# Will this change to a Trainium2 kernel pass its check?

The kernel runs 3 model parts in a row (ditl, santa, persimmon) on the 8 cores of one Trainium2 chip. It is written with Tile and Bass and kept as a source tree under src/, which a build step joins into one file. The check builds it, runs it in the instruction-level simulator with the race detector on, and compares the outputs with a reference. The source before the change passes.

## The change

~~~diff
--- a/src/ditl/attention.py
+++ b/src/ditl/attention.py
@@ -5,26 +5,29 @@
 def unit(env, m, g, h):
     nc, c, index = env.nc, env.consts, 2 * g + h
     lo, free = 64 * h, 64 - 64 * h
-    queries = slice(g * 512, (g + 1) * 512)
+    queries = m.q[:, h, g].rearrange("p r i -> p (r i)")
+    keys = m.k[:, h].rearrange("p r t -> p (r t)")
     def score(i):
         def f(pair):
-            q = m.q[lo : lo + 64, h, (4 * g + i) * 128 : (4 * g + i + 1) * 128]
+            q = queries[lo : lo + 64, i * 128 : (i + 1) * 128]
             for b in range(2):
-                last = nc.tensor.matmul(pair[:, b, :], q, m.k[lo : lo + 64, h, b * 512 : (b + 1) * 512], start=True, stop=True)
+                last = nc.tensor.matmul(pair[:, b, :], q, keys[lo : lo + 64, b * 512 : (b + 1) * 512], start=True, stop=True)
             return last, pair.rearrange("p b f -> p (b f)"), m.mw[:, index, free + i : free + i + 1]
         return f
     def key(j):
         def f(bank):
-            last = nc.tensor.matmul(bank, m.k[:, h, j * 128 : (j + 1) * 128], m.q[:, h, queries], start=True, stop=True)
+            last = nc.tensor.matmul(bank, keys[:, j * 128 : (j + 1) * 128], queries, start=True, stop=True)
             return last, bank, m.pt[:, index % 2, j, :]
         return f
     def turn(t):
         return nc.tensor.transpose(t, m.mw[:, index, :], c.ident[:])
     def shift(t):
-        out = m.q[free : free + 64, h, queries].rearrange("p (b f) -> p b f", b=4)
+        out = queries[free : free + 64].rearrange("p (b f) -> p b f", b=4)
         src = t[free : free + 64].unsqueeze(1).broadcast_to([64, 4, 128])
         return nc.vector.tensor_tensor(out=out, in0=src, in1=c.blocks[free : free + 64], op=MUL)
     def weigh(j, bank):
+        if index + j == 0:
+            env.stream.go(nc.tensor)
         for i in range(4):
             last = nc.tensor.matmul(bank[:, 65 * i : 65 * i + 65], m.pt[:, index % 2, j, i * 128 : (i + 1) * 128], m.v[:, j, h, :],
                                     start=j == 0 and i == 0, stop=j == 7, skip_group_check=True)
--- a/src/ditl/layer.py
+++ b/src/ditl/layer.py
@@ -5,13 +5,13 @@
 from src.santa import weights as santa_weights
 def start(env):
     nc, m = env.nc, env.ditl
+    weights.mod(env)
+    mod.load(env, m)
     for i, (p, n, rows) in enumerate(tokens.own_rows(env.ins["ditl_x"], env.pid)):
         (nc.sync, nc.scalar)[i % 2].dma_start(out=m.x[p : p + n, :], in_=rows)
-    mod.load(env, m)
-    weights.mod(env)
-    weights.qkv(env)
+    weights.q(env, (0,))
     pack = columns.Pack(m.rows)
-    for name in ("b_q", "b_k", "b_v", "b_up"):
+    for name in ("b_q", "b_k", "b_up"):
         pack.load(nc.scalar, name, env.ins["ditl_" + name])
     qkv.load(env, m)
     out.load(env, m)
@@ -19,29 +19,42 @@
 def run(env):
     nc, tc = env.nc, env.tc
     m = env.ditl = env.arena.table("a", plan.TABLE)
-    with tc.collective(replica_groups=ALL, shared_outs=[m.hs0[:], m.hs1[:], m.modrow[:], m.mixes[:]], sems=4) as cc:
+    landing = [m.modrow[:], m.q[0:64, 0], m.q[64:128, 1], m.k[0:64, 0], m.k[64:128, 1], m.v[:, :, :, 0:64], m.mixes[:]]
+    with tc.collective(replica_groups=ALL, shared_outs=landing, sems=5) as cc:
         pack = start(env)
         c = consts.build(env)
-        ln.first(env, m)
-        exchange.gather(cc, 0, m.hs0[:], m.xt0[:], "R p k i -> S p R k i")
-        exchange.gather(cc, 1, m.hs1[:], m.xt1[:], "R p k i -> S p R k i")
         mod.compute(env, m)
-        exchange.gather(cc, 2, m.modrow[:], m.own_rows[:].unsqueeze(1), "R i o f -> S o R i f")
+        exchange.gather(cc, 0, m.modrow[:], m.own_rows[:].unsqueeze(1), "R i o f -> S o R i f")
+        turned = ln.first(env, m)
+        pack.turn(nc, env.arena.bank(7), c.ident)
+        pack.out(nc, m.bias[:], "b_q", "b_k")
+        pack.out(nc, m.bup[:], "b_up", "b_up")
         qkv.prepare(env, m)
-        pack.turn(nc, env.arena.bank(7), c.ident)
-        pack.out(nc, m.bias[:], "b_q", "b_v")
-        pack.out(nc, m.bup[:], "b_up", "b_up")
+        env.stream.hold()
+        weights.q(env, (1,))
+        weights.k(env)
+        weights.v(env)
+        mod.spread(env, m)
+        ln.scale_first(env, m, turned)
+        for i, (name, own, dst) in enumerate((("q", m.qo, m.q), ("k", m.ko, m.k))):
+            qkv.turned(env, m, name, own, 8 * i, i)
+            for h in range(2):
+                rows, last = slice(64 * h, 64 * h + 64), h == 1
+                if i == 0:
+                    exchange.scatter(cc, 1, dst[rows, h], own[rows].rearrange("p s (g i) -> p s g i", g=2), "R p S g i -> S p g R i", wait=last, acquire=dst[:])
+                else:
+                    exchange.scatter(cc, 2, dst[rows, h], own[rows], "R p S t -> S p R t", wait=last, acquire=dst[:])
+        qkv.values(env, m)
+        exchange.scatter(cc, 3, m.v[:, :, :, 0:64], m.vo[:].rearrange("p s (h f) -> p s h f", h=2), "R p S h f -> S p R h f", acquire=m.v[:])
         env.stream.hold()
         weights.out(env)
-        weights.up(env, range(0, 7))
-        mod.spread(env, m)
-        qkv.run(env, m)
-        weights.up(env, range(7, 8))
+        weights.up(env, range(0, 5))
         out.base(env, m, m.x, 0, m.bo)
         attention.run(env, m)
         for g, mix in enumerate((m.mix0, m.mix1)):
-            exchange.scatter(cc, 3, m.mixes[:, :, g, :], mix[:], "R p (S i) -> S p R i", wait=g == 1, acquire=m.mixes[:])
+            exchange.scatter(cc, 4, m.mixes[:, :, g, :], mix[:], "R p (S i) -> S p R i", wait=g == 1, acquire=m.mixes[:])
     env.stream.hold()
+    weights.up(env, range(5, 8))
     weights.down(env, range(0, 2))
     out.run(env, m)
     weights.down(env, range(2, 4))
--- a/src/ditl/ln.py
+++ b/src/ditl/ln.py
@@ -2,46 +2,39 @@
 from src.common.section import section
 from src.common.types import ACT, ADD, BF16, MUL
 from src.ditl import config as cfg
+def turned(env, m, s, x):
+    nc, c = env.nc, env.consts
+    n = norm.normalise(nc, s, m.xn[:], x[:], m.work, 2, cfg.EPS, c.minus_half)
+    nc.tensor.wait_ge(s.dve.sem, n)
+    banks = [env.arena.bank(2 + k // 4).bitcast(BF16)[:, (k % 4) * 128 : (k % 4 + 1) * 128] for k in range(8)]
+    return banks, list(norm.turn(nc, s, banks, [m.xn[:, k * 128 : (k + 1) * 128] for k in range(8)], c.ident[:]))
+def modulated(env, m, s, out, banks, first):
+    nc = env.nc
+    for k in range(8):
+        scale, shift = (m.cols[:, i + k : i + k + 1] for i in (first, first + 8))
+        if k < 4:
+            s.dve.up(nc.vector.tensor_scalar(out=out[:, k, :], in0=banks[k], scalar1=scale, scalar2=shift, op0=MUL, op1=ADD))
+        else:
+            s.act.up(nc.scalar.activation(out[:, k, :], banks[k], ACT.Identity, bias=shift, scale=scale))
 def first(env, m):
     nc, c = env.nc, env.consts
     with section(env, "a_ln1") as s:
         for i in range(2):
             norm.stats(nc, s, m.x[:, i * 512 : (i + 1) * 512], m.work, i)
-        n = norm.normalise(nc, s, m.xn[:], m.x[:], m.work, 2, cfg.EPS, c.minus_half)
-        nc.tensor.wait_ge(s.dve.sem, n)
-        banks = [env.arena.bank(k // 4).bitcast(BF16)[:, (k % 4) * 128 : (k % 4 + 1) * 128] for k in range(8)]
-        a, b = norm.turn(nc, s, banks, [m.xn[:, k:1024:8] for k in range(8)], c.ident[:])
-        for eng, up, n, lo, copy in ((nc.vector, s.dve, a, 0, nc.vector.tensor_copy), (nc.scalar, s.act, b, 4, nc.scalar.copy)):
-            src = env.arena.bank(lo // 4).bitcast(BF16)[:, 0:512].rearrange("p (k g i) -> p k g i", k=4, g=2)
-            eng.wait_ge(s.pe.sem, n)
-            for g, xt in enumerate((m.xt0, m.xt1)):
-                up.up(copy(xt[:, lo : lo + 4, :], src[:, :, g, :]))
-                s.free(up, xt)
-        s.free(s.dve, m.x, m.xn, m.work, c.minus_half, *env.arena.banks(0, 1))
-        s.free(s.act, *env.arena.banks(0, 1))
-        s.free(s.pe, c.ident, m.xn)
+        banks, _ = turned(env, m, s, m.x)
+        s.free(s.dve, m.x, m.xn, m.work, c.minus_half)
+        s.free(s.pe, c.ident, m.xn, *env.arena.banks(2))
         s.free(s.pool, m.work, c.minus_half)
-def modulate(env, m, s, g):
-    nc, hs = env.nc, (m.hs0, m.hs1)[g]
-    for k in range(8):
-        out = m.ht[:, k, g * 512 : (g + 1) * 512].rearrange("p (r i) -> p r i", r=8)
-        scale, shift = (m.cols[:, c + k : c + k + 1] for c in (cfg.C_SCALE1, cfg.C_SHIFT1))
-        if k < 6:
-            yield s.dve, s.dve.up(nc.vector.tensor_scalar(out=out, in0=hs[:, :, k, :], scalar1=scale, scalar2=shift, op0=MUL, op1=ADD))
-        else:
-            yield s.act, s.act.up(nc.scalar.activation(out, hs[:, :, k, :], ACT.Identity, bias=shift, scale=scale))
+    return banks
+def scale_first(env, m, banks):
+    with section(env, "a_ln1b") as s:
+        modulated(env, m, s, m.h, banks, cfg.C_SCALE1)
+        s.free(s.dve, m.h, m.cols, *env.arena.banks(2))
+        s.free(s.act, m.h, m.cols, *env.arena.banks(2))
 def second(env, m, s):
-    nc, c = env.nc, env.consts
-    n = norm.normalise(nc, s, m.xn[:], m.x1[:], m.work, 2, cfg.EPS, c.minus_half)
-    nc.tensor.wait_ge(s.dve.sem, n)
-    banks = [env.arena.bank(2 + k // 4).bitcast(BF16)[:, (k % 4) * 128 : (k % 4 + 1) * 128] for k in range(8)]
-    a, b = norm.turn(nc, s, banks, [m.xn[:, k * 128 : (k + 1) * 128] for k in range(8)], c.ident[:])
+    nc = env.nc
+    banks, (a, b) = turned(env, m, s, m.x1)
     nc.vector.wait_ge(s.pe.sem, a)
     nc.scalar.wait_ge(s.pe.sem, b)
-    for k in range(8):
-        scale, shift = (m.cols[:, i + k : i + k + 1] for i in (cfg.C_SCALE2, cfg.C_SHIFT2))
-        if k < 4:
-            s.dve.up(nc.vector.tensor_scalar(out=m.h2[:, k, :], in0=banks[k], scalar1=scale, scalar2=shift, op0=MUL, op1=ADD))
-        else:
-            s.act.up(nc.scalar.activation(m.h2[:, k, :], banks[k], ACT.Identity, bias=shift, scale=scale))
+    modulated(env, m, s, m.h2, banks, cfg.C_SCALE2)
 
--- a/src/ditl/mod.py
+++ b/src/ditl/mod.py
@@ -7,7 +7,7 @@
     nc.scalar.dma_start(out=m.bm[:], in_=ins["ditl_b_mod"][:].rearrange("(t f) -> t f", t=6))
 def compute(env, m):
     nc, c = env.nc, env.consts
-    ps, t = env.arena.bank(2), env.arena.bank(3)
+    ps, t = env.arena.bank(0), env.arena.bank(1)
     ws = [env.stream.get(f"a_mod{j}") for j in range(2)]
     with section(env, "a_mod", 1) as s:
         n = s.act.up(nc.scalar.activation(m.th[:], m.cond[:], ACT.Tanh, scale=0.5))
@@ -24,18 +24,19 @@
         n = s.pe.up(nc.tensor.transpose(t[0 : cfg.MOD, 0:128], m.own[:], c.ident32[:]))
         nc.vector.wait_ge(s.pe.sem, n)
         s.dve.up(nc.vector.tensor_tensor(out=m.own_rows[:], in0=t[0 : cfg.MOD, 0:128], in1=m.bm[:], op=ADD))
-        s.free(s.pe, *ws, m.sc, m.own, c.ident32, *env.arena.banks(2, 3))
-        s.free(s.dve, m.th, m.sc, m.cond, m.own, m.own_rows, m.bm, *env.arena.banks(2, 3))
+        s.free(s.pe, *ws, m.sc, m.own, c.ident32, *env.arena.banks(0))
+        s.free(s.dve, m.th, m.sc, m.cond, m.own, m.own_rows, m.bm, *env.arena.banks(0))
         s.free(s.act, m.th, m.cond)
 def spread(env, m):
     nc, c = env.nc, env.consts
     row = m.modrow[:].rearrange("o r i f -> o (r i f)")
     cols, a = env.arena.bank(0), env.arena
     with section(env, "a_spread", 1) as s:
-        for at, first, step in ((cfg.C_SCALE1, cfg.SCALE1, 8), (cfg.C_SHIFT1, cfg.SHIFT1, 8), (cfg.C_SCALE2, cfg.SCALE2, 1), (cfg.C_SHIFT2, cfg.SHIFT2, 1)):
+        for at, first in ((cfg.C_SCALE1, cfg.SCALE1), (cfg.C_SHIFT1, cfg.SHIFT1), (cfg.C_SCALE2, cfg.SCALE2), (cfg.C_SHIFT2, cfg.SHIFT2)):
             for k in range(8):
-                part = row[:, first + k : first + 1024 : 8] if step == 8 else row[:, first + 128 * k : first + 128 * k + 128]
+                part = row[:, first + 128 * k : first + 128 * k + 128]
                 last = nc.tensor.matmul(cols[:, at + k : at + k + 1], part, c.ones[0:1, 0:1], start=True, stop=True)
+        env.stream.go(nc.tensor)
         nc.vector.wait_ge(s.pe.sem, s.pe.up(last))
         flat = m.cols[:].rearrange("p (a b k) -> p a b k", a=2, b=2)
         src = cols[:, 0:32].rearrange("p (a b k) -> p a b k", a=2, b=2)
@@ -44,11 +45,11 @@
         s.free(s.dve, m.cols)
         for g, first in enumerate((cfg.GATE1, cfg.GATE2)):
             for half in range(2):
-                bank = a.bank(2 + 2 * g + half)
+                bank = a.bank(4 + 2 * g + half)
                 n = s.pe.up(nc.tensor.matmul(bank, c.ones[0:1, :], row[:, first + half * 512 : first + half * 512 + 512], start=True, stop=True))
                 nc.scalar.wait_ge(s.pe.sem, n)
                 s.act.up(nc.scalar.copy(m.gate[:, g, half * 512 : (half + 1) * 512], bank))
-        s.free(s.pe, m.modrow, c.ones, *a.banks(0, 2, 4, 5))
+        s.free(s.pe, m.modrow, c.ones, *a.banks(0, 4, 5, 6, 7))
         s.free(s.dve, *a.banks(0, 1))
-        s.free(s.act, m.gate, *a.banks(2, 4, 5))
+        s.free(s.act, m.gate, *a.banks(4, 5, 6, 7))
 
--- a/src/ditl/plan.py
+++ b/src/ditl/plan.py
@@ -12,16 +12,19 @@
     "th": ([128, 8], F32, A + 9 * KB + 64),
     "sc": ([128, 8], BF16, A + 9 * KB + 96),
     "cols": ([128, 32], F32, A + 9 * KB + 128),
-    "bias": ([128, 3], F32, A + 9 * KB + 256),
-    "bup": ([128, 32], F32, A + 9 * KB + 288),
-    "rows": ([35, 128], BF16, A + 9 * KB + 416),
-    "xt0": ([128, 8, 64], BF16, A + 10 * KB),
-    "xt1": ([128, 8, 64], BF16, A + 11 * KB),
-    "hs0": ([128, 8, 8, 64], BF16, A + 12 * KB),
-    "hs1": ([128, 8, 8, 64], BF16, A + 20 * KB),
-    "ht": ([128, 8, 1024], BF16, A + 28 * KB),
-    "q": ([128, 2, 1024], BF16, A + 44 * KB),
-    "k": ([128, 2, 1024], BF16, A + 48 * KB),
+    "bias": ([128, 16], F32, A + 9 * KB + 256),
+    "bup": ([128, 32], F32, A + 9 * KB + 320),
+    "rows": ([48, 128], BF16, A + 9 * KB + 448),
+    "y": ([128, 1024], BF16, A + 10 * KB),
+    "pt": ([128, 2, 8, 512], BF16, A + 12 * KB),
+    "hid": ([128, 32, 128], BF16, A + 28 * KB),
+    "h": ([128, 8, 128], BF16, A + 28 * KB),
+    "qo": ([128, 8, 128], BF16, A + 30 * KB),
+    "ko": ([128, 8, 128], BF16, A + 32 * KB),
+    "vo": ([128, 8, 128], BF16, A + 34 * KB),
+    "bv": ([128, 1024], BF16, A + 36 * KB),
+    "q": ([128, 2, 2, 8, 64], BF16, A + 44 * KB),
+    "k": ([128, 2, 8, 128], BF16, A + 48 * KB),
     "v": ([128, 8, 2, 65], BF16, A + 52 * KB),
     "mw": ([128, 4, 128], BF16, A + 54 * KB + 256),
     "mixq": ([128, 8, 128], BF16, A + 55 * KB + 256),
@@ -30,15 +33,11 @@
     "mix1": ([128, 512], BF16, A + 59 * KB),
     "mixes": ([128, 8, 2, 64], BF16, A + 60 * KB),
     "h2": ([128, 8, 128], BF16, A + 62 * KB),
-    "bv": ([128, 128], BF16, A + 57 * KB + 512),
     "bo": ([128, 1024], BF16, A + 64 * KB),
     "bd": ([128, 1024], BF16, A + 66 * KB),
     "gate": ([128, 2, 1024], F32, A + 68 * KB),
-    "modrow": ([1, 8, 6, 128], BF16, A + 84 * KB),
     "xg": ([128, 1024], F32, A + 76 * KB),
     "tmp": ([128, 1024], F32, A + 80 * KB),
-    "y": ([128, 1024], BF16, A + 10 * KB),
-    "pt": ([128, 2, 8, 512], BF16, A + 12 * KB),
-    "hid": ([128, 32, 128], BF16, A + 28 * KB),
+    "modrow": ([1, 8, 6, 128], BF16, A + 84 * KB),
 }
 
--- a/src/ditl/qkv.py
+++ b/src/ditl/qkv.py
@@ -1,45 +1,48 @@
 from src.common.section import section
 from src.common.types import ACT, ADD
 from src.common.weights import broadcast
-from src.ditl import ln
 def load(env, m):
-    env.nc.scalar.dma_start(out=m.bv[:], in_=broadcast(env.ins["ditl_b_v"], 128))
+    env.nc.scalar.dma_start(out=m.bv[:], in_=broadcast(env.ins["ditl_b_v"], 1024))
 def prepare(env, m):
     nc = env.nc
     for h, lo in ((0, 64), (1, 0)):
-        nc.vector.memset(m.q[lo : lo + 64, h, :], 0.0)
-        nc.vector.memset(m.k[lo : lo + 64, h, :], 1.0)
-    nc.gpsimd.memset(m.v[:], 1.0)
-    nc.gpsimd.memset(m.mw[:], 0.0)
-def run(env, m):
-    nc, w, a = env.nc, env.stream.get("a_qkv"), env.arena
-    with section(env, "a_qkv") as s:
-        for g in range(2):
-            cols = slice(g * 512, (g + 1) * 512)
-            scaled = list(ln.modulate(env, m, s, g))
-            if g:
-                env.stream.go(nc.vector)
-            banks = [a.bank(2 + 3 * g + i) for i in range(3)]
-            for i in range(2):
+        nc.vector.memset(m.q[lo : lo + 64, h], 0.0)
+        nc.vector.memset(m.k[lo : lo + 64, h], 1.0)
+    nc.vector.memset(m.v[:, :, :, 64:65], 1.0)
+    nc.vector.memset(m.mw[:], 0.0)
+def turned(env, m, name, out, first, which):
+    nc, a = env.nc, env.arena
+    ws = [env.stream.get(f"a_{name}{j}") for j in range(2)]
+    banks = (0, 1) if name == "q" else (4, 5)
+    with section(env, f"a_{name}", which) as s:
+        for half, b in enumerate(banks):
+            ps = a.bank(b)
+            for i in range(4):
                 for k in range(8):
-                    if i == 0:
-                        nc.tensor.wait_ge(scaled[k][0].sem, scaled[k][1])
-                    last = nc.tensor.matmul(banks[i], w[:, i, k, :], m.ht[:, k, cols], start=k == 0, stop=k == 7)
-                n, dst, bias = s.pe.up(last), (m.q, m.k)[i], m.bias[:, i : i + 1]
+                    w = ws[k // 4][:, k % 4, (4 * half + i) * 128 : (4 * half + i + 1) * 128]
+                    last = nc.tensor.matmul(ps[:, i * 128 : (i + 1) * 128], w, m.h[:, k, :], start=k == 0, stop=k == 7)
+            n, pairs = s.pe.up(last), slice(4 * half, 4 * half + 4)
+            bias = m.bias[:, first + 4 * half : first + 4 * half + 4]
+            if half == 0:
                 nc.vector.wait_ge(s.pe.sem, n)
+                s.dve.up(nc.vector.tensor_tensor(out=out[:, pairs, :], in0=ps.rearrange("p (s t) -> p s t", s=4), in1=bias.unsqueeze(2).broadcast_to([128, 4, 128]), op=ADD))
+            else:
                 nc.scalar.wait_ge(s.pe.sem, n)
-                s.dve.up(nc.vector.tensor_scalar_add(dst[0:64, 0, cols], banks[i][0:64], bias[0:64]))
-                s.act.up(nc.scalar.activation(dst[64:128, 1, cols], banks[i][64:128], ACT.Identity, bias=bias[64:128]))
-            for t in range(4):
-                for k in range(8):
-                    tokens = m.ht[:, k, g * 512 + t * 128 : g * 512 + (t + 1) * 128]
-                    last = nc.tensor.matmul(banks[2][:, t * 128 : (t + 1) * 128], tokens, w[:, 2, k, :], start=k == 0, stop=k == 7)
+                for i in range(4):
+                    s.act.up(nc.scalar.activation(out[:, 4 + i, :], ps[:, i * 128 : (i + 1) * 128], ACT.Identity, bias=bias[:, i : i + 1]))
+        s.free(s.pe, m.h, *ws, *a.banks(*banks))
+        s.free(s.dve, out, m.bias, *a.banks(banks[0]))
+        s.free(s.act, out, m.bias, *a.banks(banks[1]))
+def values(env, m):
+    nc, a = env.nc, env.arena
+    ws = [env.stream.get(f"a_v{j}") for j in range(2)]
+    with section(env, "a_v") as s:
+        for half in range(2):
+            ps, cols = a.bank(6 + half), slice(512 * half, 512 * half + 512)
+            for k in range(8):
+                last = nc.tensor.matmul(ps, m.h[:, k, :], ws[k // 4][:, k % 4, cols], start=k == 0, stop=k == 7)
             nc.vector.wait_ge(s.pe.sem, s.pe.up(last))
-            src, bias = banks[2].rearrange("p (t h f) -> p t h f", t=4, h=2), m.bv[:].rearrange("p (h f) -> p h f", h=2)
-            s.dve.up(nc.vector.tensor_tensor(out=m.v[:, 4 * g : 4 * g + 4, :, 0:64], in0=src, in1=bias.unsqueeze(1).broadcast_to([128, 4, 2, 64]), op=ADD))
-            s.free(s.dve, (m.hs0, m.hs1)[g])
-            s.free(s.act, (m.hs0, m.hs1)[g])
-        s.free(s.pe, w, m.ht)
-        s.free(s.dve, m.q, m.k, m.v, m.ht, m.cols, m.bias, m.bv, *a.banks(2, 4, 5, 6, 7))
-        s.free(s.act, m.q, m.k, m.ht, m.cols, m.bias, *a.banks(2, 4, 5, 6, 7))
+            s.dve.up(nc.vector.tensor_tensor(out=m.vo[:, 4 * half : 4 * half + 4, :].rearrange("p s f -> p (s f)"), in0=ps, in1=m.bv[:, cols], op=ADD))
+        s.free(s.pe, m.h, *ws, *a.banks(6, 7))
+        s.free(s.dve, m.vo, m.bv, *a.banks(6, 7))
 
--- a/src/ditl/weights.py
+++ b/src/ditl/weights.py
@@ -1,18 +1,23 @@
-from src.common.weights import interleaved, tiled
+from src.common.weights import tiled
 def mod(env):
     w = env.ins["ditl_w_mod"].rearrange("(p k) c -> p k c", k=8)
     for j in range(2):
-        env.stream.load(f"a_mod{j}", [128, 4, 768], lambda t, j=j: [(t[:], w[:, 4 * j : 4 * j + 4, :])])
-def qkv(env):
-    names = ["ditl_w_q", "ditl_w_k", "ditl_w_v"]
-    env.stream.load("a_qkv", [128, 3, 8, 128], lambda t: [(t[:, i], interleaved(env.ins[n], 0, 1024, 8)) for i, n in enumerate(names)])
+        env.stream.load(f"a_mod{j}", [128, 4, 768], lambda t, j=j: [(t[:], w[:, 4 * j : 4 * j + 4, :])], slot=j)
+def rows(env, name, slots, js=None):
+    for j in js if js is not None else range(len(slots)):
+        env.stream.load(f"a_{name}{j}", [128, 4, 1024], lambda t, j=j: [(t[:], tiled(env.ins[f"ditl_w_{name}"], 4 * j, 4))], slot=slots[j])
+def q(env, js=None):
+    rows(env, "q", (2, 3), js)
+def k(env):
+    rows(env, "k", (4, 5))
+def v(env):
+    rows(env, "v", (6, 7))
 def out(env):
-    for j in range(2):
-        env.stream.load(f"a_o{j}", [128, 4, 1024], lambda t, j=j: [(t[:], tiled(env.ins["ditl_w_o"], 4 * j, 4))])
+    rows(env, "o", (8, 9))
 def up(env, js):
     for j in js:
-        env.stream.load(f"a_up{j}", [128, 8, 512], lambda t, j=j: [(t[:], tiled(env.ins["ditl_w_up"], 0, 8, (512 * j, 512 * j + 512)))])
+        part = (512 * j, 512 * j + 512)
+        env.stream.load(f"a_up{j}", [128, 8, 512], lambda t, part=part: [(t[:], tiled(env.ins["ditl_w_up"], 0, 8, part))], slot=(10, 11, 0, 1, 2, 3, 4, 5)[j])
 def down(env, js):
-    for j in js:
-        env.stream.load(f"a_down{j}", [128, 4, 1024], lambda t, j=j: [(t[:], tiled(env.ins["ditl_w_down"], 4 * j, 4))])
+    rows(env, "down", (6, 7, 8, 9, 10, 11, 0, 1), js)
 
--- a/src/main.py
+++ b/src/main.py
@@ -11,8 +11,6 @@
 def input_shard_spec():
     return {
         "ditl_w_mod": (None, EIGHT), "ditl_b_mod": (EIGHT,),
-        "ditl_w_q": (None, EIGHT), "ditl_w_k": (None, EIGHT), "ditl_w_v": (None, EIGHT),
-        "ditl_b_q": (EIGHT,), "ditl_b_k": (EIGHT,), "ditl_b_v": (EIGHT,),
         "santa_w_q": (None, EIGHT), "santa_b_q": (EIGHT,),
         "santa_w_up": (None, EIGHT), "santa_b_up": (EIGHT,), "santa_w_down": (EIGHT, None),
         **{f"persimmon_w_{n}": (None, EIGHT) for n in "qkvo"}, **{f"persimmon_b_{n}": (EIGHT,) for n in "qkvo"},
--- a/src/persimmon/weights.py
+++ b/src/persimmon/weights.py
@@ -5,10 +5,10 @@
 def values(env, js):
     w = env.ins["persimmon_v_past"].rearrange("b h s d -> (b h s d)").rearrange("(g p f) -> p g f", p=128, f=512)
     for j in js:
-        env.stream.load(f"c_v{j}", [128, 8, 512], lambda t, j=j: [(t[:], w[:, 8 * j : 8 * j + 8, :])], slot=(10, 3, 4)[j])
+        env.stream.load(f"c_v{j}", [128, 8, 512], lambda t, j=j: [(t[:], w[:, 8 * j : 8 * j + 8, :])], slot=(8, 9, 2)[j])
 def projections(env):
     for i, n in enumerate("qkv"):
-        env.stream.load(f"c_w{n}", [128, 16, 256], lambda t, n=n: [(t[:], env.ins[f"persimmon_w_{n}"].rearrange("(p k) c -> p k c", k=16))], slot=(3, 4, 9)[i])
+        env.stream.load(f"c_w{n}", [128, 16, 256], lambda t, n=n: [(t[:], env.ins[f"persimmon_w_{n}"].rearrange("(p k) c -> p k c", k=16))], slot=(9, 2, 3)[i])
 def out(env):
-    env.stream.load("c_o", [128, 16, 256], lambda t: [(t[:], env.ins["persimmon_w_o"].rearrange("(k p) c -> p k c", p=128))], slot=9)
+    env.stream.load("c_o", [128, 16, 256], lambda t: [(t[:], env.ins["persimmon_w_o"].rearrange("(k p) c -> p k c", p=128))], slot=3)
 
--- a/src/santa/weights.py
+++ b/src/santa/weights.py
@@ -1,15 +1,15 @@
 from src.common.weights import tiled
 def projections(env):
     ins, load, shape = env.ins, env.stream.load, dict(p=128, k=8)
-    load("b_kv", [128, 2, 2, 8, 128], lambda t: [(t[:, i], ins[n].rearrange("(h p k) c -> p h k c", **shape)) for i, n in enumerate(("santa_w_k", "santa_w_v"))], slot=9)
-    load("b_q", [128, 2, 8, 256], lambda t: [(t[:], ins["santa_w_q"].rearrange("(h p k) c -> p h k c", **shape))], slot=10)
+    load("b_kv", [128, 2, 2, 8, 128], lambda t: [(t[:, i], ins[n].rearrange("(h p k) c -> p h k c", **shape)) for i, n in enumerate(("santa_w_k", "santa_w_v"))], slot=2)
+    load("b_q", [128, 2, 8, 256], lambda t: [(t[:], ins["santa_w_q"].rearrange("(h p k) c -> p h k c", **shape))], slot=3)
 def out(env, js):
     for j in js:
-        env.stream.load(f"b_o{j}", [128, 2, 2048], lambda t, j=j: [(t[:], tiled(env.ins["santa_w_o"], 2 * j, 2))], slot=(11, 0, 1, 2, 3, 4, 9, 10)[j])
+        env.stream.load(f"b_o{j}", [128, 2, 2048], lambda t, j=j: [(t[:], tiled(env.ins["santa_w_o"], 2 * j, 2))], slot=(4, 5, 6, 7, 8, 9, 2, 3)[j])
 def up(env):
     for j in range(4):
-        env.stream.load(f"b_up{j}", [128, 4, 1024], lambda t, j=j: [(t[:], tiled(env.ins["santa_w_up"], 4 * j, 4))], slot=5 + j)
+        env.stream.load(f"b_up{j}", [128, 4, 1024], lambda t, j=j: [(t[:], tiled(env.ins["santa_w_up"], 4 * j, 4))], slot=(10, 11, 0, 1)[j])
 def down(env):
     for j in range(4):
-        env.stream.load(f"b_down{j}", [128, 2, 2048], lambda t, j=j: [(t[:], tiled(env.ins["santa_w_down"], 2 * j, 2))], slot=(11, 0, 1, 2)[j])
+        env.stream.load(f"b_down{j}", [128, 2, 2048], lambda t, j=j: [(t[:], tiled(env.ins["santa_w_down"], 2 * j, 2))], slot=(4, 5, 6, 7)[j])
 
~~~

## Review

The change reworks the ditl section: memory plan, stream slots, bank use, collectives and the order of sections. Which files make up src, and where do the stream, the section helper, the arena and the exchange helpers lie?

~~~text
$ wc -l src/*
    1 src/NAME
  206 src/build.py
   28 src/common/arena.py
   63 src/common/attend.py
   15 src/common/columns.py
   48 src/common/consts.py
   10 src/common/env.py
   17 src/common/exchange.py
   18 src/common/groups.py
   19 src/common/norm.py
   26 src/common/section.py
   29 src/common/stream.py
   17 src/common/tokens.py
   14 src/common/types.py
    8 src/common/weights.py
   54 src/ditl/attention.py
    7 src/ditl/config.py
   39 src/ditl/ffn.py
   60 src/ditl/layer.py
   46 src/ditl/ln.py
   53 src/ditl/mod.py
   37 src/ditl/out.py
   43 src/ditl/plan.py
   44 src/ditl/qkv.py
   17 src/ditl/weights.py
   30 src/main.py
    6 src/persimmon/config.py
   19 src/persimmon/keys.py
   29 src/persimmon/layer.py
   24 src/persimmon/ln.py
   17 src/persimmon/out.py
   41 src/persimmon/plan.py
   25 src/persimmon/prepare.py
   21 src/persimmon/proj.py
   50 src/persimmon/rotate.py
   22 src/persimmon/scores.py
   25 src/persimmon/softmax.py
   48 src/persimmon/values.py
   13 src/persimmon/weights.py
   62 src/santa/attention.py
    6 src/santa/config.py
   50 src/santa/ffn.py
   37 src/santa/fold.py
   59 src/santa/layer.py
   38 src/santa/ln.py
   33 src/santa/out.py
   43 src/santa/plan.py
   52 src/santa/qkv.py
   14 src/santa/weights.py
 1683 total
~~~

The listing named the files, among them src/common/stream.py, section.py, arena.py, exchange.py, columns.py, norm.py and env.py. What does stream.py say about slots, hold, go and the waits?

~~~text
$ grep -rnE . src/common/stream.py
1:from src.common.types import BF16, KB
2:SLOT = 8 * KB
3:SLOTS = 12
4:class Stream:
5:    def __init__(self, env, base):
6:        self.env, self.base, self.next, self.loads = env, base, 0, {}
7:        self.sems = [env.tc.alloc_semaphore(f"slot{i}") for i in range(SLOTS)]
8:        self.gate, self.held, self.opened, self.passed = env.tc.alloc_semaphore("gate"), 0, 0, 0
9:    def hold(self):
10:        self.held += 1
11:    def go(self, engine):
12:        self.opened += 1
13:        engine.nop().then_inc(self.gate, 1)
14:    def load(self, name, shape, srcs, slot=None, eng=None):
15:        slot = self.next % SLOTS if slot is None else slot
16:        self.next = slot + 1
17:        t = self.env.arena.place(f"w_{name}", shape, BF16, self.base + slot * SLOT)
18:        parts, done = srcs(t), {}
19:        with self.env.tc.tile_critical(name=f"load_{name}", done=done):
20:            if self.passed < self.held:
21:                self.passed = self.held
22:                self.env.nc.sync.wait_ge(self.gate, self.held)
23:            for view, src in parts:
24:                (eng or self.env.nc.sync).dma_start(out=view, in_=src).then_inc(self.sems[slot], 16)
25:            done[(self.sems[slot], 16 * len(parts))] = [t[:]]
26:        self.loads[name] = t
27:        return t
28:    def get(self, name):
29:        return self.loads[name]
~~~

The listing named src/common/arena.py with 28 lines. How are tables and banks turned into tiles, and does bank(b) share one tile with its neighbour bank?

~~~text
$ grep -rnE . src/common/arena.py
1:from src.common.types import F32, KB, P
2:SLAB = 207 * KB
3:BANK = 512
4:class Arena:
5:    def __init__(self, nc, stack):
6:        self.nc = nc
7:        self.base = -(-nc.sbuf_base // 32) * 32
8:        self.slab = stack.enter_context(nc.sbuf_tensor("slab", [P, SLAB // 4], F32))
9:        assert nc.sbuf_base == self.base + SLAB
10:        pairs = [nc.alloc_psum_tensor(f"pair{i}", [P, 2, BANK], F32) for i in range(2)]
11:        self.psum = [pairs[0], pairs[0], pairs[1], pairs[1], *(nc.alloc_psum_tensor(f"bank{i}", [P, 1, BANK], F32) for i in range(4, 8))]
12:    def place(self, name, shape, dtype, at):
13:        size = 4 if dtype == F32 else 2
14:        for d in shape[1:]:
15:            size *= d
16:        assert at % 32 == 0 and at + size <= SLAB, (name, at, size)
17:        return self.nc.alloc_sbuf_tensor_at(name, list(shape), dtype, offset=self.base + at)
18:    def table(self, layer, rows):
19:        out = Table()
20:        for name, (shape, dtype, at) in rows.items():
21:            setattr(out, name, self.place(f"{layer}_{name}", shape, dtype, at))
22:        return out
23:    def bank(self, i, n=1):
24:        return self.psum[i][:, :, :] if n == 2 else self.psum[i][:, i % 2 if i < 4 else 0, :]
25:    def banks(self, *which):
26:        return list({id(self.psum[i]): self.psum[i] for i in which}.values())
27:class Table:
28:    pass
~~~

The listing named src/common/exchange.py with 17 lines. What do gather and scatter do with the index, the pattern, wait and acquire?

~~~text
$ grep -rnE . src/common/exchange.py
1:from src.common.types import ADD
2:class Due:
3:    total = {}
4:def _land(cc, slot, inc, wait, acquire, sources=()):
5:    key = (id(cc), slot)
6:    Due.total[key] = Due.total.get(key, 0) + inc
7:    if wait:
8:        cc.wait_inc(cc.sems[slot], Due.total.pop(key), acquire=[acquire], acquire_for_writing=list(sources))
9:def gather(cc, slot, dst, src, pattern, wait=True, acquire=None):
10:    inc = cc.remote_dma_broadcast_einops(dst, src, remote_sem=cc.sems[slot], repeat=pattern)
11:    _land(cc, slot, inc, wait, dst if acquire is None else acquire)
12:def scatter(cc, slot, dst, src, pattern, wait=True, acquire=None, **sizes):
13:    inc = cc.remote_dma_broadcast_einops(dst, src, remote_sem=cc.sems[slot], rearrange=pattern, sizes=sizes or None)
14:    _land(cc, slot, inc, wait, dst if acquire is None else acquire)
15:def reduce(cc, slot, dst, src, pattern, **sizes):
16:    inc = cc.remote_dma_broadcast_einops(dst, src, remote_sem=cc.sems[slot], reduce=pattern, op=ADD, sizes=sizes or None)
17:    _land(cc, slot, inc, True, dst, [src])
~~~

The stream counts holds in a Python number, held; each go raises the one semaphore gate, and the first load after a hold makes nc.sync wait until gate reaches held; banks 0,1 share pair0 and banks 2,3 share pair1. In src/ditl/layer.py, what is the old order of hold, load and section, and what follows the changed part?

~~~text
$ cat -n src/ditl/layer.py | sed -n '1,60p'
1	from src.common import columns, consts, exchange, tokens
2	from src.common.types import ALL
3	from src.ditl import attention, ffn, ln, mod, out, plan, qkv, weights
4	from src.santa import layer as santa
5	from src.santa import weights as santa_weights
6	def start(env):
7	    nc, m = env.nc, env.ditl
8	    for i, (p, n, rows) in enumerate(tokens.own_rows(env.ins["ditl_x"], env.pid)):
9	        (nc.sync, nc.scalar)[i % 2].dma_start(out=m.x[p : p + n, :], in_=rows)
10	    mod.load(env, m)
11	    weights.mod(env)
12	    weights.qkv(env)
13	    pack = columns.Pack(m.rows)
14	    for name in ("b_q", "b_k", "b_v", "b_up"):
15	        pack.load(nc.scalar, name, env.ins["ditl_" + name])
16	    qkv.load(env, m)
17	    out.load(env, m)
18	    return pack
19	def run(env):
20	    nc, tc = env.nc, env.tc
21	    m = env.ditl = env.arena.table("a", plan.TABLE)
22	    with tc.collective(replica_groups=ALL, shared_outs=[m.hs0[:], m.hs1[:], m.modrow[:], m.mixes[:]], sems=4) as cc:
23	        pack = start(env)
24	        c = consts.build(env)
25	        ln.first(env, m)
26	        exchange.gather(cc, 0, m.hs0[:], m.xt0[:], "R p k i -> S p R k i")
27	        exchange.gather(cc, 1, m.hs1[:], m.xt1[:], "R p k i -> S p R k i")
28	        mod.compute(env, m)
29	        exchange.gather(cc, 2, m.modrow[:], m.own_rows[:].unsqueeze(1), "R i o f -> S o R i f")
30	        qkv.prepare(env, m)
31	        pack.turn(nc, env.arena.bank(7), c.ident)
32	        pack.out(nc, m.bias[:], "b_q", "b_v")
33	        pack.out(nc, m.bup[:], "b_up", "b_up")
34	        env.stream.hold()
35	        weights.out(env)
36	        weights.up(env, range(0, 7))
37	        mod.spread(env, m)
38	        qkv.run(env, m)
39	        weights.up(env, range(7, 8))
40	        out.base(env, m, m.x, 0, m.bo)
41	        attention.run(env, m)
42	        for g, mix in enumerate((m.mix0, m.mix1)):
43	            exchange.scatter(cc, 3, m.mixes[:, :, g, :], mix[:], "R p (S i) -> S p R i", wait=g == 1, acquire=m.mixes[:])
44	    env.stream.hold()
45	    weights.down(env, range(0, 2))
46	    out.run(env, m)
47	    weights.down(env, range(2, 4))
48	    santa.load(env)
49	    ffn.up(env, m)
50	    weights.down(env, range(4, 6))
51	    santa_weights.projections(env)
52	    weights.down(env, range(6, 8))
53	    ffn.down(env, m)
54	    santa.early(env)
55	def finish(env):
56	    tc, m = env.tc, env.ditl
57	    with tc.collective(replica_groups=ALL, shared_outs=[env.y0_all[:, :, :]], sems=1) as cc:
58	        exchange.gather(cc, 0, env.y0_all[:, :, :], m.y[:], "R p f -> S R p f")
59	    for p, n, rows in tokens.all_rows(env.outs[0]):
60	        env.nc.sync.dma_start(out=rows.rearrange("i r f -> r i f"), in_=env.y0_all[:, p : p + n, :])
~~~

Slots are placed at base + slot * 8 KB and one gate counter serves the whole stream. Which lines of src call stream.hold, stream.go, stream.get or stream.load?

~~~text
$ grep -rnE 'stream\.|Stream\(|load\(|semaphore' src
src/ditl/layer.py:10:    mod.load(env, m)
src/ditl/layer.py:15:        pack.load(nc.scalar, name, env.ins["ditl_" + name])
src/ditl/layer.py:16:    qkv.load(env, m)
src/ditl/layer.py:17:    out.load(env, m)
src/ditl/layer.py:34:        env.stream.hold()
src/ditl/layer.py:44:    env.stream.hold()
src/ditl/layer.py:48:    santa.load(env)
src/ditl/mod.py:4:def load(env, m):
src/ditl/mod.py:11:    ws = [env.stream.get(f"a_mod{j}") for j in range(2)]
src/ditl/weights.py:5:        env.stream.load(f"a_mod{j}", [128, 4, 768], lambda t, j=j: [(t[:], w[:, 4 * j : 4 * j + 4, :])])
src/ditl/weights.py:8:    env.stream.load("a_qkv", [128, 3, 8, 128], lambda t: [(t[:, i], interleaved(env.ins[n], 0, 1024, 8)) for i, n in enumerate(names)])
src/ditl/weights.py:11:        env.stream.load(f"a_o{j}", [128, 4, 1024], lambda t, j=j: [(t[:], tiled(env.ins["ditl_w_o"], 4 * j, 4))])
src/ditl/weights.py:14:        env.stream.load(f"a_up{j}", [128, 8, 512], lambda t, j=j: [(t[:], tiled(env.ins["ditl_w_up"], 0, 8, (512 * j, 512 * j + 512)))])
src/ditl/weights.py:17:        env.stream.load(f"a_down{j}", [128, 4, 1024], lambda t, j=j: [(t[:], tiled(env.ins["ditl_w_down"], 4 * j, 4))])
src/ditl/ffn.py:10:            ps, w = a.bank(4 + j % 4), env.stream.get(f"a_up{j}")
src/ditl/ffn.py:30:            w = env.stream.get(f"a_down{k // 4}")
src/ditl/qkv.py:5:def load(env, m):
src/ditl/qkv.py:15:    nc, w, a = env.nc, env.stream.get("a_qkv"), env.arena
src/ditl/qkv.py:21:                env.stream.go(nc.vector)
src/ditl/out.py:6:def load(env, m):
src/ditl/out.py:22:    ws = [env.stream.get(f"a_o{j}") for j in range(2)]
src/ditl/out.py:29:                env.stream.go(nc.tensor)
src/main.py:27:        env.stream = Stream(env, 104 * KB)
src/common/stream.py:7:        self.sems = [env.tc.alloc_semaphore(f"slot{i}") for i in range(SLOTS)]
src/common/stream.py:8:        self.gate, self.held, self.opened, self.passed = env.tc.alloc_semaphore("gate"), 0, 0, 0
src/common/stream.py:14:    def load(self, name, shape, srcs, slot=None, eng=None):
src/common/columns.py:5:    def load(self, eng, name, vector):
src/common/env.py:6:        self.sems = [[tc.alloc_semaphore(f"{e}{i}") for e in ENGINES] for i in range(2)]
src/santa/layer.py:15:        env.stream.hold()
src/santa/layer.py:23:    env.stream.hold()
src/santa/layer.py:30:    env.stream.hold()
src/santa/layer.py:50:def load(env):
src/santa/layer.py:52:    env.pack_b = fold.load(env, env.santa)
src/santa/fold.py:4:def load(env, m):
src/santa/fold.py:10:        pack.load(nc.scalar, name, env.ins["santa_" + name])
src/santa/fold.py:13:    nc, wkv, wq = env.nc, env.stream.get("b_kv"), env.stream.get("b_q")
src/santa/fold.py:27:    nc, wkv, wq, ps = env.nc, env.stream.get("b_kv"), env.stream.get("b_q"), env.arena.bank(3)
src/santa/weights.py:3:    ins, load, shape = env.ins, env.stream.load, dict(p=128, k=8)
src/santa/weights.py:4:    load("b_kv", [128, 2, 2, 8, 128], lambda t: [(t[:, i], ins[n].rearrange("(h p k) c -> p h k c", **shape)) for i, n in enumerate(("santa_w_k", "santa_w_v"))], slot=9)
src/santa/weights.py:5:    load("b_q", [128, 2, 8, 256], lambda t: [(t[:], ins["santa_w_q"].rearrange("(h p k) c -> p h k c", **shape))], slot=10)
(62 lines in all)
~~~

For the collective, which lines of lib handle shared_outs, wait_inc and acquire?

~~~text
$ grep -rnE 'shared_outs|def wait_inc|def collective|acquire_for_writing|def tile_critical|def remote_dma_broadcast_einops|def manual_schedule' lib/concourse
(library or docs, not printed)
~~~

The result pointed to lib/concourse/tile.py, line 629 on and wait_inc at 727, for the collective. What does the collective's contract there say of landing buffers and of local writes to them?

~~~text
$ cat -n lib/concourse/tile.py | sed -n '605,684p'
(library or docs, not printed)
~~~

Those lines gave the contract of the collective. In lib/concourse/tile.py from 685 on, what does wait_inc do with acquire?

~~~text
$ cat -n lib/concourse/tile.py | sed -n '685,764p'
(library or docs, not printed)
~~~

By the docstring of wait_inc, this core's later accesses to a buffer in acquire= wait for the announced arrivals, as do this core's writes to an SBUF write block shared with such a buffer. The change lands m.v[:, :, :, 0:64] remotely while qkv.prepare writes m.v[:, :, :, 64:65] locally, 2 bytes of each 130. The write block is the point in doubt for m.v. Which lines of lib name the write block?

~~~text
$ grep -rnE '[Ww]rite[ _-]?block|WRITE_BLOCK' lib/concourse
(library or docs, not printed)
~~~

lib/concourse/isa_rust.pyi line 35 names STATE_BUF_WRITE_BLOCK_SIZE, and line 42 mentions a write block. What do those lines say of the block's size?

~~~text
$ cat -n lib/concourse/isa_rust.pyi | sed -n '1,70p'
(library or docs, not printed)
~~~

The stub in isa_rust.pyi gives the block size without a value, and the detector's granule stays unread. tile.py lines 741 to 742 show that blocks count for wait_inc; isa_rust.pyi lines 40 to 43 concern the end of the usable SBUF. The open question for the check: is the memset of the ones column of m.v ordered with the peers' landing of m.v?

## Verdict

1. The change replaces the gather of hs0 and hs1 by scatters of q, k and v. m.v was written locally; now peers land columns 0:64 and qkv.prepare sets column 64.
2. Stream: in ditl, two holds and two goes become three and three (spread, weigh, out.py line 29). Slots stay 0 to 11, and each load names its own tile in done (stream.py line 25); no deadlock was found, though tile_critical was not read.
3. SBUF: h, qo, ko, vo and bv lie at A+28 to A+38 KB beside pt (A+12 to A+28 KB) and before hid is filled. No live overlap was found.
4. PSUM: compute uses banks 0 and 1 before ln.first fills the turned banks 2 and 3, which stay live while pack.turn uses 7 and spread uses 0 and 4 to 7. Bank 7 is shared with pack.turn; its order rests on Tile, likely sound.
5. Weightiest: rows of m.v are 130 bytes, so the 2-byte memset shares write blocks with remote rows. tile.py lines 741 to 742 concern what this core does after wait_inc; this memset comes before. A peer's v send needs this core's modrow, sent from own_rows before the memset on the vector engine, and no arrival that follows the memset. The entry signal precedes the memset too. Nothing read orders the pair.
6. The detector's granule was not read, so this stays open; weighed, it likely fires as a data race on m.v.

Forecast: data race.

## The check

~~~text
tile_stack_ditl_santa_persimmon.py: 47 modules, 1540 lines
E   concourse.bass_interp.WorkerRaceCondition: Worker process crashed during simulation: 1 (exit code 1), 2 (exit code 1), 4 (exit code 1), 5 (exit code 1), 6 (exit code 1), 8 (exit code 1)
E   Worker 1 raised bass_rust.RaceCondition: Multi-core race on timed_kernel/a_v_124: prior op issued by core 0, current op issued by core 4 (detected on core 0)
E   WRITE(timed_kernel/a_v_124) without proper synchronization with prior op WRITE(timed_kernel/a_v_124) which is core 0 DVE instruction #26, but this WRITE is only synchronized with core 0 DVE instructions through #14.
E   The two writes touch different bytes of one aligned 4-byte SBUF block, which the hardware read-modify-writes as a unit.
E   Prior Instruction I-313 : DVE Memset wait:S[DMAHOSTGEN0_88]>=16 out=[dt.bfloat16@timed_kernel/a_v_124_set+64:[[1040, 128], [65, 16]]] mode=Const constant=16256  update:S[DVE_88]++1 layer=timed_kernel
E   Current Instruction I-588 :  PL RemoteDMABroadcastHostgenTriggerAnt wait:S[DVE_88]>=17 out=[dt.bfloat16@timed_kernel/a_v_124_set:[[1040, 128], [65, 16], [1, 64]]] in=[dt.bfloat16@timed_kernel/a_vo_120_set:[[1024, 128], [1, 1024]]] contiguous_bytes=128 remote_sem=127 remote_sem_name=collective_3_88 local_sem_update=SyncUpdate(sync_type='semaphore', id=145, ant_name='DMAHOSTGEN2_88', update_mode='sem-add-imm', update_value=16, update_reg=None) src_stride_d=256 src_stride_i=262144 src_stride_j=128 dst_stride_s=260 dst_stride_i=262144 dst_stride_j=130 dim_i=128 dim_j=2 dst_shared=False cce=0 cce_dtype=0 replica_group_size=8 port_peer_only=False  layer=timed_kernel
E   Prior WRITE AP: PhysicalAccessPattern(ap=[[1040, 128], [65, 16]], offset=64, dtype=dt.bfloat16, dynamic_ap_info=None, memref='timed_kernel/a_v_124', memsetref='timed_kernel/a_v_124_set', shape_register=None, bass_ap=None)
E   Current WRITE AP: PhysicalAccessPattern(ap=[[1040, 128], [65, 2], [1, 64]], offset=520, dtype=dt.bfloat16, dynamic_ap_info=None, memref='timed_kernel/a_v_124', memsetref='timed_kernel/a_v_124_set', shape_register=None, bass_ap=None)
E   Shadow view of prior WRITE:164
E   Shadow view of current WRITE:535
E   Prior Instruction Traceback:
E     File "test_sim_stack_ditl_santa_persimmon.py", line 1161, in test_tile_stack_ditl_santa_persimmon
E       _rtest()
E     File "test_sim_stack_ditl_santa_persimmon.py", line 867, in test_tile_stack_ditl_santa_persimmon
E       _ret = tile_stack_ditl_santa_persimmon_kernel(tc, ins, outs)
E     File "src/main.py:26, in tile_stack_ditl_santa_persimmon_kernel
E       ditl_layer__run(env)
E     File "src/ditl/layer.py:32, in ditl_layer__run
E       ditl_qkv__prepare(env, m)
E     File "src/ditl/qkv.py:11, in ditl_qkv__prepare
E       nc.vector.memset(m.v[:, :, :, 64:65], 1.0)
E   Current Instruction Traceback:
E     File "test_sim_stack_ditl_santa_persimmon.py", line 1161, in test_tile_stack_ditl_santa_persimmon
E       _rtest()
E     File "test_sim_stack_ditl_santa_persimmon.py", line 867, in test_tile_stack_ditl_santa_persimmon
E       _ret = tile_stack_ditl_santa_persimmon_kernel(tc, ins, outs)
E     File "src/main.py:26, in tile_stack_ditl_santa_persimmon_kernel
E       ditl_layer__run(env)
E     File "src/ditl/layer.py:48, in ditl_layer__run
E       common_exchange__scatter(cc, 3, m.v[:, :, :, 0:64], m.vo[:].rearrange("p s (h f) -> p s h f", h=2), "R p S h f -> S p R h f", acquire=m.v[:])
E     File "src/common/exchange.py:13, in common_exchange__scatter
E       inc = cc.remote_dma_broadcast_einops(dst, src, remote_sem=cc.sems[slot], rearrange=pattern, sizes=sizes or None)
E     File "concourse/tile.py", line 989, in remote_dma_broadcast_einops
E     File "concourse/bass.py", line 830, in remote_dma_broadcast_einops
E   (The other workers' errors are in this exception's `raised`, and on stderr.)
1 failed
~~~

## Finding the cause

The run names a DVE memset of m.v (src/ditl/qkv.py line 11) against the landing of core 4's values in one 4-byte block: rows of 65 bf16 put the ones column beside remote bytes. Which lines of src/ditl read or write m.v or rely on 65 columns?

~~~text
$ grep -rnE 'm\.v\b|\b65\b|260|\"v\"|\"mw\"' src/ditl
src/ditl/layer.py:22:    landing = [m.modrow[:], m.q[0:64, 0], m.q[64:128, 1], m.k[0:64, 0], m.k[64:128, 1], m.v[:, :, :, 0:64], m.mixes[:]]
src/ditl/layer.py:48:        exchange.scatter(cc, 3, m.v[:, :, :, 0:64], m.vo[:].rearrange("p s (h f) -> p s h f", h=2), "R p S h f -> S p R h f", acquire=m.v[:])
src/ditl/plan.py:28:    "v": ([128, 8, 2, 65], BF16, A + 52 * KB),
src/ditl/plan.py:29:    "mw": ([128, 4, 128], BF16, A + 54 * KB + 256),
src/ditl/attention.py:32:            last = nc.tensor.matmul(bank[:, 65 * i : 65 * i + 65], m.pt[:, index % 2, j, i * 128 : (i + 1) * 128], m.v[:, j, h, :],
src/ditl/attention.py:36:        out = bank[:, 0:260].rearrange("p (t f) -> p t f", t=4)
src/ditl/attention.py:55:        s.free(s.pe, m.q, m.k, m.v, m.pt, m.mw, m.mixq, c.ident, *env.arena.banks(*range(8)))
src/ditl/weights.py:14:    rows(env, "v", (6, 7))
src/ditl/qkv.py:11:    nc.vector.memset(m.v[:, :, :, 64:65], 1.0)
~~~

The listing gives one row width at plan.py line 28, one memset at qkv.py line 11 and one reader at attention.py line 32; mw starts 2 KB + 256 bytes after v. Do the other workers' errors in check.log name m.v alone, or a further tile?

~~~text
$ grep -rnE 'race on|The two writes|without proper|Prior Instruction I|Worker [0-9] raised|RaceCondition|SemaphoreRace' check.log
31:bass_rust.RaceCondition: Multi-core race on timed_kernel/a_v_124: prior op issued by core 1, current op issued by core 4 (detected on core 1)
91:bass_rust.RaceCondition: Multi-core race on timed_kernel/a_v_124: prior op issued by core 7, current op issued by core 4 (detected on core 7)
151:bass_rust.RaceCondition: Multi-core race on timed_kernel/a_v_124: prior op issued by core 4, current op issued by core 0 (detected on core 4)
211:bass_rust.RaceCondition: Multi-core race on timed_kernel/a_v_124: prior op issued by core 0, current op issued by core 4 (detected on core 0)
271:bass_rust.RaceCondition: Multi-core race on timed_kernel/a_v_124: prior op issued by core 3, current op issued by core 4 (detected on core 3)
331:bass_rust.RaceCondition: Multi-core race on timed_kernel/a_v_124: prior op issued by core 5, current op issued by core 4 (detected on core 5)
389:E   concourse.bass_interp.WorkerRaceCondition: Worker process crashed during simulation: 1 (exit code 1), 2 (exit code 1), 4 (exit code 1), 5 (exit code 1), 6 (exit code 1), 8 (exit code 1)
390:E   Worker 1 raised bass_rust.RaceCondition: Multi-core race on timed_kernel/a_v_124: prior op issued by core 0, current op issued by core 4 (detected on core 0)
391:E   WRITE(timed_kernel/a_v_124) without proper synchronization with prior op WRITE(timed_kernel/a_v_124) which is core 0 DVE instruction #26, but this WRITE is only synchronized with core 0 DVE instructions through #14.
393:E   The two writes touch different bytes of one aligned 4-byte SBUF block, which the hardware read-modify-writes as a unit.
395:E   Prior Instruction I-313 : DVE Memset wait:S[DMAHOSTGEN0_88]>=16 out=[dt.bfloat16@timed_kernel/a_v_124_set+64:[[1040, 128], [65, 16]]] mode=Const constant=16256  update:S[DVE_88]++1 layer=timed_kernel
~~~

Every race in the listing names a_v, with an op of core 4, or on core 4 one of core 0, as the current one; the one prior instruction printed is core 0's memset, and no other tile is named. Does a row of 66 elements, with both tail elements set locally, end the shared 4-byte blocks?

The message names two unordered writes of a_v in one aligned 4-byte block: the DVE memset #26 (qkv.py line 11) and a peer's scatter of values (layer.py line 48), which is synchronized with that core's DVE only through #14. The change made m.v a remote landing for columns 0:64 and cut the local memset down to column 64. With rows of 65 bf16, 130 bytes, the ones of head 0 at bytes 128 to 130 share block 128 to 132 with head 1's first element, and the ones of head 1 at 258 to 260 share block 256 to 260 with its last. A peer's send follows this core's modrow, whose own_rows precede the memset, so nothing orders it. Padding rows to 66 puts remote bytes in 0 to 128 and local bytes in 128 to 132.

~~~diff
--- a/src/ditl/attention.py
+++ b/src/ditl/attention.py
@@ -29,7 +29,7 @@
         if index + j == 0:
             env.stream.go(nc.tensor)
         for i in range(4):
-            last = nc.tensor.matmul(bank[:, 65 * i : 65 * i + 65], m.pt[:, index % 2, j, i * 128 : (i + 1) * 128], m.v[:, j, h, :],
+            last = nc.tensor.matmul(bank[:, 65 * i : 65 * i + 65], m.pt[:, index % 2, j, i * 128 : (i + 1) * 128], m.v[:, j, h, 0:65],
                                     start=j == 0 and i == 0, stop=j == 7, skip_group_check=True)
         return last
     def norm(s, bank):
--- a/src/ditl/plan.py
+++ b/src/ditl/plan.py
@@ -25,7 +25,7 @@
     "bv": ([128, 1024], BF16, A + 36 * KB),
     "q": ([128, 2, 2, 8, 64], BF16, A + 44 * KB),
     "k": ([128, 2, 8, 128], BF16, A + 48 * KB),
-    "v": ([128, 8, 2, 65], BF16, A + 52 * KB),
+    "v": ([128, 8, 2, 66], BF16, A + 52 * KB),
     "mw": ([128, 4, 128], BF16, A + 54 * KB + 256),
     "mixq": ([128, 8, 128], BF16, A + 55 * KB + 256),
     "rec": ([128, 4, 4], F32, A + 57 * KB + 256),
--- a/src/ditl/qkv.py
+++ b/src/ditl/qkv.py
@@ -8,7 +8,7 @@
     for h, lo in ((0, 64), (1, 0)):
         nc.vector.memset(m.q[lo : lo + 64, h], 0.0)
         nc.vector.memset(m.k[lo : lo + 64, h], 1.0)
-    nc.vector.memset(m.v[:, :, :, 64:65], 1.0)
+    nc.vector.memset(m.v[:, :, :, 64:66], 1.0)
     nc.vector.memset(m.mw[:], 0.0)
 def turned(env, m, name, out, first, which):
     nc, a = env.nc, env.arena
~~~

The race on a_v should be gone, because each remote row and each local tail now fill whole 4-byte blocks; v takes 2112 bytes and ends before mw at 2304. The check likely passes, with a small risk that a later fault was hidden behind this race.

~~~text
tile_stack_ditl_santa_persimmon.py: 47 modules, 1540 lines
Relative error of output 0 in the simulator: 2.321e-03
Relative error of output 1 in the simulator: 4.631e-03
Relative error of output 2 in the simulator: 4.878e-03
1 passed
~~~

The fix was run again with one part left out at a time (lines of the changed kernel):
- src/ditl/attention.py:32: needed; without it: E   AssertionError: matmul output free dimension mismatch: expected 66 (rhs free dimension), but got 65
- src/ditl/plan.py:28: needed; without it: E   IndexError: slice (Some(64), Some(66), None) for dimension 3 is out of range [0, 65] for [128, 8, 2, 65]
- src/ditl/qkv.py:11: not needed, the check passes without it.

What is left of the fix, which passes:

~~~diff
--- a/src/ditl/attention.py
+++ b/src/ditl/attention.py
@@ -29,7 +29,7 @@
         if index + j == 0:
             env.stream.go(nc.tensor)
         for i in range(4):
-            last = nc.tensor.matmul(bank[:, 65 * i : 65 * i + 65], m.pt[:, index % 2, j, i * 128 : (i + 1) * 128], m.v[:, j, h, :],
+            last = nc.tensor.matmul(bank[:, 65 * i : 65 * i + 65], m.pt[:, index % 2, j, i * 128 : (i + 1) * 128], m.v[:, j, h, 0:65],
                                     start=j == 0 and i == 0, stop=j == 7, skip_group_check=True)
         return last
     def norm(s, bank):
--- a/src/ditl/plan.py
+++ b/src/ditl/plan.py
@@ -25,7 +25,7 @@
     "bv": ([128, 1024], BF16, A + 36 * KB),
     "q": ([128, 2, 2, 8, 64], BF16, A + 44 * KB),
     "k": ([128, 2, 8, 128], BF16, A + 48 * KB),
-    "v": ([128, 8, 2, 65], BF16, A + 52 * KB),
+    "v": ([128, 8, 2, 66], BF16, A + 52 * KB),
     "mw": ([128, 4, 128], BF16, A + 54 * KB + 256),
     "mixq": ([128, 8, 128], BF16, A + 55 * KB + 256),
     "rec": ([128, 4, 4], F32, A + 57 * KB + 256),
~~~

## Why

The change makes m.v a landing tile: peers write columns 0:64 (src/ditl/layer.py line 48), while qkv.prepare sets column 64 (src/ditl/qkv.py line 11). With 65 bf16 per row, head 0's ones fill bytes 128 to 130 and head 1's first value bytes 130 to 132, one aligned 4-byte block. The detector reported core 0's memset, DVE instruction #26, against core 4's write, which was synchronized with core 0's DVE only through #14. Rows of 66, with attention reading 0:65, passed, also with the memset left at column 64. The runs do not isolate the missing order, since none kept 65 columns and added a wait.

Here, rows of 65 held while each core itself wrote m.v, failed once peers' unordered writes shared 4-byte blocks with the local memset, and rows of 66 held with those peers' writes.

Read before the verdict: src/ditl/layer.py:1-60, lib/concourse/tile.py:605-684, lib/concourse/tile.py:685-764, lib/concourse/isa_rust.pyi:1-70.
